# Will this change to a Trainium2 kernel pass its check?

The kernel runs 4 model parts in a row (eva02, gmlpl, whispd, pythia410) on the 8 cores of one Trainium2 chip. It is written with Tile and Bass and kept as a source tree under src/, which a build step joins into one file. The check builds it, runs it in the instruction-level simulator with the race detector on, and compares the outputs with a reference. The source before the change passes.

## The change

~~~diff
--- a/src/pythia410/steps.py
+++ b/src/pythia410/steps.py
@@ -5,14 +5,17 @@
 def turn_keys(env, k, p, chunks, banks=(4, 6), on_act=(1,)):
     with Section(env, f"pythia_keys_{chunks[0]}") as s:
         cache.turn_keys(env, s, p, k, chunks, banks, on_act)
+        warm(env, s, k, 3)
 def tokens(env, k, p, y, idle=0):
     with Section(env, "pythia_in") as s:
         warm(env, s, k, idle)
         u = project.enter(env, s, p, k, y, 0)
-        env.fill.put(s, 2) or warm(env, s, k, 8)
+        env.fill.put(s, 2, (7, 5))
+        warm(env, s, k, 3)
         prime(env, s, k, Act.Gelu_apprx_tanh)
         ha, hm = project.activations(env, s, p, k, (4, 6), u)
-        env.fill.put(s, 1) or warm(env, s, k, 2)
+        env.fill.put(s, 1)
+        warm(env, s, k, 2)
         t = project.qkv(env, s, p, k, 2, ha)
         up = output.up(env, s, p, 3, hm)
         got = project.rotate(env, s, p, 2, t)
--- a/src/whispd/cross_attention.py
+++ b/src/whispd/cross_attention.py
@@ -3,6 +3,7 @@
 from src.common.arena import BF16
 from src.common.env import AX
 from src.common.section import wait
+from src.common.warm import warm
 from src.whispd import config as c
 def attend(env, s, p, k, queries):
     nc, a = env.nc, env.arena
@@ -15,6 +16,7 @@
         for i in range(2):
             mm = nc.tensor.matmul(a.pair(h, 384, c.T)[:, i, :], lhsT=p.q[g][r:r + 64, :], rhs=p.ckt[g][r:r + 64, i * 384:(i + 1) * 384], start=True, stop=True)
         scored.append(s.pe(mm))
+    warm(env, s, k, 2)
     env.fill.put(s, 1, hold=True)
     for h in range(c.HEADS):
         ps = a.pair(h, 384, c.T)
--- a/src/whispd/self_attention.py
+++ b/src/whispd/self_attention.py
@@ -29,7 +29,7 @@
         wait(nc.tensor, keys, queries)
         nc.tensor.matmul(banks[h], lhsT=k.half[:], rhs=p.mask[:], start=True, stop=False)
         scored.append(s.pe(nc.tensor.matmul(banks[h], lhsT=p.q[g][r:r + 64, :c.HALF], rhs=p.kt[g][r:r + 64, :], start=False, stop=True)))
-    warm(env, s, k, 3)
+    warm(env, s, k, 5)
     neg, tot = p.neg[:c.HALF, :], p.sum[:c.HALF, :]
     wait(nc.vector, scored[1])
     t01 = s.dve(nc.vector.tensor_reduce(out=neg[:, 0:2], in_=a.pair(0, c.T, c.HALF), axis=AX.X, op=Alu.max, negate=True))
--- a/src/whispd/steps.py
+++ b/src/whispd/steps.py
@@ -20,7 +20,7 @@
 def self_attend(env, k, p):
     with Section(env, "whisp_self") as s:
         ready = turn(env, s, p, k, p.xn, p.ht, (4, 6), "g_a", "b_a", None)
-        warm(env, s, k, 3)
+        warm(env, s, k, 4)
         s.keep(ready, p.xn)
         prime(env, s, k, Act.Exp)
         got = self_attention.project(env, s, p, k, ready)
@@ -40,6 +40,7 @@
         s.keep(ticks[-1], p.mixt, p.wo)
         t = norm_sum(env, s, p.ln[1], ps, ticks, p.hi, p.xn)
         env.fill.put(s, 2, (7, 5))
+        warm(env, s, k, 2)
         ready = turn(env, s, p, k, p.xn, p.ht, (4, 6), "g_c", "b_c", t)
         low = low_part(env, s, ps, p.hi, p.lo)
         s.keep(ready, p.xn)
@@ -58,6 +59,7 @@
         def beside():
             prime(env, s, k, Act.Gelu_apprx_tanh)
             env.fill.put(s, 2, (7, 6))
+            warm(env, s, k, 3)
         t = cross_attention.join(env, s, p, beside)
         u = cross_attention.turn_mix(env, s, p, k, 4, t)
         ticks = back(env, s, ps, p.cmixt, p.wco, u)
@@ -72,10 +74,11 @@
     with Section(env, "whisp_ffn") as s:
         warm(env, s, k, idle)
         ready = turn(env, s, p, k, p.xn, p.ht, (4, 6), "g_m", "b_m", None)
+        warm(env, s, k, 3)
         s.keep(s.now("pe"), p.xn)
         prime(env, s, k, Act.Gelu_apprx_tanh)
         hid = ffn.up(env, s, p, (0, 1, 2), ready)
-        warm(env, s, k, 1)
+        warm(env, s, k, 2)
         ffn.down_partial(env, s, p, 2, hid, ready)
         s.keep(hid, env.arena.pairs[0], env.arena.pairs[1])
 def seed_finish(env, k, p):
~~~

## Review

The change adds or lengthens warm calls and replaces two "or warm" fallbacks after env.fill.put. The question is which bank warm writes, what it waits on, and what put does with hold and the bank tuple.

~~~text
$ cat -n src/common/warm.py | sed -n '1,70p'
1	from src.common.section import wait
2	BANK = 7
3	def warm(env, s, k, n):
4	    if not n:
5	        return None
6	    from_ident = k.ident[:].unsqueeze(1).to_broadcast([128, 4, 128])
7	    wait(env.nc.tensor, s.used.get(BANK))
8	    for _ in range(n):
9	        mm = env.nc.tensor.matmul(env.arena.bank(BANK), lhsT=k.ident[:], rhs=from_ident, start=True, stop=True)
10	    t = s.pe(mm)
11	    s.keep(t, k.ident, *env.arena.homes([BANK]))
12	    return t
13	def prime(env, s, k, func):
14	    wait(env.nc.scalar, s.primed)
15	    s.primed = s.act(env.nc.scalar.activation(out=k.prime[:], in_=k.ones[:, :1], func=func))
16	    s.keep(s.primed, k.prime, k.ones)
17	class Fill:
18	    def __init__(self, env):
19	        self.env, self.first, self.left, self.held = env, [], [], []
20	    def add(self, work, needs=False):
21	        self.left.append((work, needs))
22	    def urge(self, work):
23	        self.first.append((work, False))
24	    def put(self, s, n=1, banks=(BANK,), hold=False):
25	        found = bool(self.first or self.left)
26	        for i in range(min(n, len(self.first) + len(self.left))):
27	            bank = banks[i % len(banks)]
28	            work, needs = (self.first or self.left).pop(0)
29	            self.settle(s, None if needs else bank)
30	            wait(self.env.nc.tensor, *(s.used.values() if needs else [s.used.get(bank)]))
31	            body = work(s, bank)
32	            next(body)
33	            self.held.append((bank, body))
34	            if not hold:
35	                self.settle(s, bank)
36	        return found
37	    def settle(self, s, bank=None):
38	        for held in [h for h in self.held if bank in (None, h[0])]:
39	            self.held.remove(held)
40	            try:
41	                next(held[1])
42	            except StopIteration as stop:
43	                s.used[held[0]] = stop.value
44	                s.keep(stop.value, *self.env.arena.homes([held[0]]))
~~~

warm writes only bank 7 in these lines, waits on s.used.get(7) and does not record itself in s.used; put with hold leaves its body unsettled. Candidate hazards: scores or outputs living in bank 7, missing s.used entries, kept tiles. What lies in bank 7 around the new warm in cross_attention?

~~~text
$ cat -n src/whispd/cross_attention.py | sed -n '1,80p'
1	from concourse.mybir import AluOpType as Alu
2	from concourse.mybir import ActivationFunctionType as Act
3	from src.common.arena import BF16
4	from src.common.env import AX
5	from src.common.section import wait
6	from src.whispd import config as c
7	def attend(env, s, p, k, queries):
8	    nc, a = env.nc, env.arena
9	    stats = p.pay[:, c.COLS // 2:]
10	    out = a.bank(6, c.COLS, c.T).rearrange("p (h e) -> p h e", h=c.HEADS)
11	    scored, expd, turned, copied, valued = [], [], [], [], []
12	    wait(nc.tensor, queries)
13	    for h in range(c.HEADS):
14	        g, r = c.head_rows(h)
15	        for i in range(2):
16	            mm = nc.tensor.matmul(a.pair(h, 384, c.T)[:, i, :], lhsT=p.q[g][r:r + 64, :], rhs=p.ckt[g][r:r + 64, i * 384:(i + 1) * 384], start=True, stop=True)
17	        scored.append(s.pe(mm))
18	    env.fill.put(s, 1, hold=True)
19	    for h in range(c.HEADS):
20	        ps = a.pair(h, 384, c.T)
21	        wait(nc.vector, scored[h])
22	        top = s.dve(nc.vector.tensor_reduce(out=stats[:, h:h + 1], in_=ps, axis=AX.XY, op=Alu.max, negate=True))
23	        wait(nc.scalar, top)
24	        expd.append(s.act(nc.scalar.activation(out=p.cp[h][:].rearrange("p (i n) -> p i n", i=2), in_=ps, func=Act.Exp, bias=stats[:, h:h + 1], accum_out=stats[:, 3 + h:4 + h])))
25	    env.fill.settle(s)
26	    def turn(h):
27	        pt = a.bank16(2 * h, c.ST * c.T).rearrange("p (s t) -> p s t", s=c.ST)
28	        wait(nc.tensor, expd[h])
29	        for i in range(c.ST):
30	            tr = nc.tensor.transpose(pt[:, i, :], p.cp[h][:, i * 128:(i + 1) * 128], k.ident[:c.T, :c.T])
31	        turned.append(s.pe(tr))
32	        wait(nc.vector, turned[h], valued[h - 2] if h > 1 else None)
33	        copied.append(s.dve(nc.vector.tensor_copy(p.cpt[h % 2][:], pt)))
34	    def values(h):
35	        wait(nc.tensor, copied[h])
36	        for i in range(c.ST):
37	            mm = nc.tensor.matmul(out[:, h, :], lhsT=p.cpt[h % 2][:, i, :], rhs=p.cv[:, i, h * 64:(h + 1) * 64], start=i == 0, stop=i == c.ST - 1)
38	        valued.append(s.pe(mm))
39	    turn(0), turn(1), values(0), turn(2), values(1), values(2)
40	    wait(nc.vector, expd)
41	    r = s.dve(nc.vector.reciprocal(p.sum[:], stats[:, 3:6]))
42	    wait(nc.vector, r, valued[-1])
43	    done = s.dve(nc.vector.tensor_tensor(out=p.pay[:, :c.COLS // 2].bitcast(BF16).rearrange("p (h e) -> p h e", h=c.HEADS), in0=out, in1=p.sum[:].unsqueeze(2).to_broadcast([c.T, c.HEADS, 64]), op=Alu.mult))
44	    s.keep(valued[-1], *p.q, *p.ckt, p.cv, *p.cp, *p.cpt, k.ident)
45	    s.keep(done, p.pay, p.sum, *a.pairs[:4])
46	    return done
47	def join(env, s, p, beside):
48	    nc = env.nc
49	    stats = p.pays[:, :, c.COLS // 2:].rearrange("p (i j) s -> p i j s", i=2)
50	    neg, tot = stats[:, :, :, 0:3], stats[:, :, :, 3:6]
51	    view = lambda i, n: p.fm[:, i, :n * 12].rearrange("p (i j s) -> p i j s", i=n, j=4)
52	    low, w, den = view(0, 1), view(1, 2), view(2, 1)
53	    both = [c.OWN, 2, 4, 3]
54	    def dve(inst):
55	        t = s.dve(inst)
56	        wait(nc.vector, t)
57	        return t
58	    dve(nc.vector.tensor_tensor(out=low, in0=neg[:, 0:1], in1=neg[:, 1:2], op=Alu.min))
59	    t = dve(nc.vector.tensor_tensor(out=w, in0=low.to_broadcast(both), in1=neg, op=Alu.subtract))
60	    wait(nc.scalar, t)
61	    wait(nc.vector, s.act(nc.scalar.activation(out=p.fm[:, 1, :], in_=p.fm[:, 1, :], func=Act.Exp)))
62	    beside()
63	    dve(nc.vector.tensor_tensor(out=w, in0=w, in1=tot, op=Alu.mult))
64	    dve(nc.vector.tensor_tensor(out=den, in0=w[:, 0:1], in1=w[:, 1:2], op=Alu.add))
65	    dve(nc.vector.reciprocal(p.fm[:, 3, :12], p.fm[:, 2, :12]))
66	    dve(nc.vector.tensor_tensor(out=w, in0=w, in1=view(3, 1).to_broadcast(both), op=Alu.mult))
67	    for i in range(2):
68	        share = p.fm[:, 1, i * 12:(i + 1) * 12].rearrange("p (j h) -> p j h", j=4).unsqueeze(3).to_broadcast([c.OWN, 4, 3, 64])
69	        heads = p.pays[:, 4 * i:4 * i + 4, :c.COLS // 2].bitcast(BF16).rearrange("p j (h e) -> p j h e", h=3)
70	        t = s.dve(nc.vector.tensor_tensor(out=p.cmix[:, i, :].rearrange("p (j h e) -> p j h e", j=4, h=3), in0=heads, in1=share, op=Alu.mult))
71	    wait(nc.vector, t)
72	    done = s.dve(nc.vector.tensor_tensor(out=p.cmix[:, 0, :], in0=p.cmix[:, 0, :], in1=p.cmix[:, 1, :], op=Alu.add))
73	    s.keep(done, p.pays, p.fm)
74	    return done
75	def turn_mix(env, s, p, k, bank, ready, free=None):
76	    nc = env.nc
77	    ps = env.arena.bank16(bank, c.KT * c.OWN).rearrange("p (k t) -> p k t", k=c.KT)
78	    wait(nc.tensor, ready, free)
79	    for kt in range(c.KT):
80	        tr = nc.tensor.transpose(ps[:, kt, :], p.cmix[:, 0, kt * 128:(kt + 1) * 128], k.ident[:c.OWN, :c.OWN])
~~~

s.used and s.keep belong to Section. The question is how keep, used and pe counts behave in section.py when a later keep names the same home.

~~~text
$ cat -n src/common/section.py | sed -n '1,80p'
1	from collections import namedtuple
2	Tick = namedtuple("Tick", "line n")
3	class Line:
4	    def __init__(self, tc, name, step=1):
5	        self.sem, self.step, self.n = tc.alloc_semaphore(name), step, 0
6	    def mark(self, inst):
7	        inst.then_inc(self.sem, self.step)
8	        self.n += self.step
9	        return Tick(self, self.n)
10	    @property
11	    def now(self):
12	        return Tick(self, self.n)
13	def flat(ticks):
14	    for t in ticks:
15	        if isinstance(t, (list, tuple)) and not isinstance(t, Tick):
16	            yield from flat(t)
17	        elif t is not None:
18	            yield t
19	def wait(engine, *ticks):
20	    top = {}
21	    for t in flat(ticks):
22	        if t.n > top.get(t.line, 0):
23	            top[t.line] = t.n
24	    for line, n in top.items():
25	        engine.wait_ge(line.sem, n)
26	class Section:
27	    def __init__(self, env, name):
28	        self.env, self.name, self.done = env, name, {}
29	        self.lines, self.kept, self.used, self.primed = env.lines, {}, {}, None
30	    def __enter__(self):
31	        for line in self.lines.values():
32	            line.n = 0
33	        self.guard = self.env.tc.tile_critical(name=self.name, done=self.done)
34	        self.guard.__enter__()
35	        return self
36	    def __exit__(self, *error):
37	        if error[0] is None:
38	            self.env.fill.settle(self)
39	            for (_, line), (tensor, n) in self.kept.items():
40	                self.done.setdefault((line.sem, n), []).append(tensor[:])
41	            for line in self.lines.values():
42	                if line.n:
43	                    self.done.setdefault((line.sem, line.n), [])
44	        return self.guard.__exit__(*error)
45	    def pe(self, inst):
46	        return self.lines["pe"].mark(inst)
47	    def act(self, inst):
48	        return self.lines["act"].mark(inst)
49	    def dve(self, inst):
50	        return self.lines["dve"].mark(inst)
51	    def pool(self, inst):
52	        return self.lines["pool"].mark(inst)
53	    def now(self, name):
54	        return self.lines[name].now
55	    def keep(self, ticks, *tensors):
56	        for tick in flat([ticks]):
57	            for tensor in tensors:
58	                key = tensor.name, tick.line
59	                if tick.n > self.kept.get(key, (None, 0))[1]:
60	                    self.kept[key] = tensor, tick.n
~~~

In cross_attention the c.HEADS scores sit in a.pair(h) and the values output in a.bank(6), so whether bank 7 is free depends on the arena's pair numbering. The question is which pair and home the arena gives bank 7, and how banks are declared.

~~~text
$ cat -n src/common/arena.py | sed -n '1,60p'
1	from concourse import mybir
2	BF16, F32, U8 = mybir.dt.bfloat16, mybir.dt.float32, mybir.dt.uint8
3	WIDTH = {BF16: 2, F32: 4, U8: 1}
4	BASE = 16512
5	TOP = 229312
6	HOME = (0, 0, 1, 1, 2, 2, 3, 4)
7	class Zone:
8	    def __init__(self, nc, name, start, end):
9	        self.nc, self.name, self.start, self.end, self.at, self.high = nc, name, start, end, start, start
10	    def take(self, name, shape, dtype=BF16):
11	        size = WIDTH[dtype]
12	        for n in shape[1:]:
13	            size *= n
14	        size = (size + 31) // 32 * 32
15	        assert self.at + size <= self.end, f"zone {self.name}: {name} needs {size} bytes, {self.end - self.at} left"
16	        tensor = self.nc.alloc_sbuf_tensor_at(name, list(shape), dtype, offset=self.at)
17	        self.at += size
18	        self.high = max(self.high, self.at)
19	        return tensor
20	    def rewind(self, to=None):
21	        self.at = self.start if to is None else to
22	class Arena:
23	    def __init__(self, nc, zones):
24	        self.nc = nc
25	        assert nc.sbuf_base <= BASE
26	        self.slab = nc.alloc_sbuf_tensor("arena", [128, TOP - nc.sbuf_base], U8)
27	        at, self.zones = BASE, {}
28	        for name, size in zones:
29	            self.zones[name] = Zone(nc, name, at, at + size)
30	            at += size
31	        assert at <= TOP, f"zones reach {at - TOP} bytes past the end"
32	        self.pairs = [nc.alloc_psum_tensor(f"banks{i}", [128, 1 + (i < 3), 512], F32) for i in range(5)]
33	    def __getitem__(self, name):
34	        return self.zones[name]
35	    def homes(self, banks):
36	        return [self.pairs[i] for i in sorted({HOME[b] for b in banks})]
37	    def bank(self, i, n=512, rows=128):
38	        return self.pairs[HOME[i]][:rows, i % 2 if i < 6 else 0, :n]
39	    def bank16(self, i, n=1024, rows=128):
40	        return self.pairs[HOME[i]][:].bitcast(BF16)[:rows, i % 2 if i < 6 else 0, :n]
41	    def pair(self, i, n=512, rows=128):
42	        return self.pairs[i][:rows, :, :n]
~~~

HOME in arena.py line 6 sends bank 7 to pairs[4], bank 6 to pairs[3]; keep holds the largest tick per tensor and line. The pythia change appends warm to turn_keys and makes the two fallback warms in tokens unconditional. How do the pythia steps use bank 7?

~~~text
$ cat -n src/pythia410/steps.py | sed -n '1,60p'
1	from concourse.mybir import ActivationFunctionType as Act
2	from src.common.section import Section
3	from src.common.warm import prime, warm
4	from src.pythia410 import attention, cache, output, project
5	def turn_keys(env, k, p, chunks, banks=(4, 6), on_act=(1,)):
6	    with Section(env, f"pythia_keys_{chunks[0]}") as s:
7	        cache.turn_keys(env, s, p, k, chunks, banks, on_act)
8	def tokens(env, k, p, y, idle=0):
9	    with Section(env, "pythia_in") as s:
10	        warm(env, s, k, idle)
11	        u = project.enter(env, s, p, k, y, 0)
12	        env.fill.put(s, 2) or warm(env, s, k, 8)
13	        prime(env, s, k, Act.Gelu_apprx_tanh)
14	        ha, hm = project.activations(env, s, p, k, (4, 6), u)
15	        env.fill.put(s, 1) or warm(env, s, k, 2)
16	        t = project.qkv(env, s, p, k, 2, ha)
17	        up = output.up(env, s, p, 3, hm)
18	        got = project.rotate(env, s, p, 2, t)
19	        output.gelu(env, s, p, 3, up)
20	        prime(env, s, k, Act.Exp)
21	        attention.place(env, s, p, k, 4, got, ha)
22	def attend(env, k, p):
23	    with Section(env, "pythia_attend") as s:
24	        output.down(env, s, p, 0, 0, None)
25	        x, y = attention.weights(env, s, p, k, (5, 6, 2), None, lambda: output.down(env, s, p, 0, 1, None))
26	        output.attention(env, s, p, 0, attention.values(env, s, p, k, (4, 5), x, y))
27	def finish(env, k, p, idle=0):
28	    with Section(env, "pythia_out") as s:
29	        warm(env, s, k, idle)
30	        output.finish(env, s, p, k, 1)
31	def store(env, p):
32	    env.nc.sync.dma_start(out=env.outs[3][:, :], in_=p.y[:])
~~~

turn_keys has a banks parameter defaulting to (4, 6), and a warm after it would write bank 7. Which lines in src/ call or define turn_keys, and with which banks?

~~~text
$ grep -rnE 'turn_keys|tokens\(|feed_forward|env\.fill|fill\.(add|urge)|idle=' src
src/gmlpl/steps.py:15:def project_in(env, k, p, wave, idle=0, main=True):
src/gmlpl/steps.py:44:        env.fill.put(s, 1)
src/gmlpl/steps.py:46:        env.fill.put(s, 3, (7, 3, 2))
src/gmlpl/pieces.py:10:            env.fill.add(lambda s, bank, kt=kt: self.turn(s, bank, kt))
src/gmlpl/pieces.py:12:            env.fill.add(lambda s, bank, i=i: self.gate(s, bank, i), needs=i == 0)
src/gmlpl/pieces.py:14:            env.fill.add(lambda s, bank, m=m: self.main(s, bank, m))
src/gmlpl/pieces.py:68:            fill.add(lambda s, bank, m=m: self.mix(s, bank, m))
src/gmlpl/pieces.py:71:                fill.add(lambda s, bank, i=i, h=h: self.partial(s, bank, i, h), needs=i + h == 0)
src/schedule.py:45:    Source(env, w, k, env.fill)
src/schedule.py:97:    down.down(env.fill)
src/schedule.py:113:    down.rest(env.fill)
src/schedule.py:135:    pythia.turn_keys(env, k, q, pcache.CHUNKS[:3])
src/schedule.py:138:        whisp.feed_forward(env, k, w)
src/schedule.py:142:        pythia.turn_keys(env, k, q, pcache.CHUNKS[3:], (4, 5), (0, 1, 2))
src/schedule.py:149:    GmlpPieces(env, g, k, gb).output(env.fill)
src/schedule.py:152:        pythia.tokens(env, k, q, w.y)
src/schedule.py:153:        eva.pieces(env, len(env.fill.left))
src/schedule.py:173:        stream, env.fill = Stream(env), Fill(env)
src/common/section.py:38:            self.env.fill.settle(self)
src/whispd/source.py:8:            fill.add(lambda s, bank, kt=kt: self.turn(s, bank, kt))
src/whispd/source.py:11:                fill.add(lambda s, bank, g=g, h=h: self.keys(s, bank, g, h), needs=g + h == 0)
src/whispd/source.py:13:            fill.add(lambda s, bank, i=i: self.values(s, bank, i))
src/whispd/plan.py:43:        self.tokens(env, k)
src/whispd/plan.py:44:    def tokens(self, env, k):
src/whispd/steps.py:11:def enter_rows(env, k, p, bias, pair, idle=0):
src/whispd/steps.py:19:        env.fill.put(s, len(env.fill.left), (7, 5))
src/whispd/steps.py:42:        env.fill.put(s, 2, (7, 5))
src/whispd/steps.py:54:        env.fill.put(s, 2, (7, 6))
src/whispd/steps.py:60:            env.fill.put(s, 2, (7, 6))
src/whispd/steps.py:66:        env.fill.put(s, len(env.fill.left), (6, 7))
src/whispd/steps.py:71:def feed_forward(env, k, p, idle=0):
src/whispd/cross_attention.py:18:    env.fill.put(s, 1, hold=True)
src/whispd/cross_attention.py:25:    env.fill.settle(s)
src/pythia410/steps.py:5:def turn_keys(env, k, p, chunks, banks=(4, 6), on_act=(1,)):
src/pythia410/steps.py:7:        cache.turn_keys(env, s, p, k, chunks, banks, on_act)
src/pythia410/steps.py:8:def tokens(env, k, p, y, idle=0):
src/pythia410/steps.py:12:        env.fill.put(s, 2) or warm(env, s, k, 8)
src/pythia410/steps.py:15:        env.fill.put(s, 1) or warm(env, s, k, 2)
src/pythia410/steps.py:27:def finish(env, k, p, idle=0):
src/pythia410/attention.py:14:    env.fill.put(s, 1) or warm(env, s, k, 3)
(56 lines in all)
~~~

turn_keys takes its default banks (4, 6) at schedule.py line 135 and is passed (4, 5) at line 142. The tokens change sends a fill piece to bank 5, and qkv receives 2; pair 2 contains bank 5: what does qkv write and wait on?

~~~text
$ cat -n src/pythia410/project.py | sed -n '1,80p'
1	from concourse.mybir import AluOpType as Alu
2	from concourse.mybir import ActivationFunctionType as Act
3	from src.common.norm import row_apply, row_stats
4	from src.common.section import wait
5	from src.pythia410 import config as c
6	def enter(env, s, p, k, y, pair, free=None):
7	    nc = env.nc
8	    ps = env.arena.pair(pair, 512, c.B)
9	    pick = k.ident[:96, 48:96]
10	    wait(nc.tensor, free)
11	    t0 = s.pe(nc.tensor.matmul(ps[:, 0, :], lhsT=pick, rhs=y[:, 0:512], start=True, stop=True))
12	    nc.tensor.matmul(ps[:, 1, 0:256], lhsT=pick, rhs=y[:, 512:768], start=True, stop=True)
13	    t1 = s.pe(nc.tensor.matmul(ps[:, 1, 256:512], lhsT=pick, rhs=y[:, 0:256], start=True, stop=True))
14	    t = row_stats(env, s, p.ln, [(ps[:, h, :], tick) for h, tick in enumerate((t0, t1))], c.EPS)
15	    for h in range(2):
16	        wait(nc.scalar, p.ln.read[h])
17	        copied = s.act(nc.scalar.copy(p.x[:, h * 512:(h + 1) * 512], ps[:, h, :]))
18	    done = row_apply(env, s, p.ln, p.xn[:], p.x[:], [t, copied])
19	    s.keep(t1, y)
20	    s.keep(copied, env.arena.pairs[pair])
21	    s.keep(done, p.x)
22	    return done
23	def activations(env, s, p, k, banks, ready, free=None):
24	    nc = env.nc
25	    out = []
26	    wait(nc.tensor, ready, free)
27	    for bank in banks:
28	        ps = env.arena.bank16(bank, c.KT * c.B).rearrange("p (k b) -> p k b", k=c.KT)
29	        for kt in range(c.KT):
30	            tr = nc.tensor.transpose(ps[:, kt, :], p.xn[:, kt * 128:(kt + 1) * 128], k.ident[:c.B, :c.B])
31	        t = s.pe(tr)
32	        if bank == banks[0]:
33	            shape = [128, c.KT, c.B]
34	            wait(nc.vector, t)
35	            for i, (n, op) in enumerate((("g_a", Alu.mult), ("b_a", Alu.add))):
36	                u = s.dve(nc.vector.tensor_tensor(out=p.ha[:], in0=p.ha[:] if i else ps, in1=p.cols.block(n, c.KT).unsqueeze(2).to_broadcast(shape), op=op))
37	                wait(nc.vector, u)
38	        else:
39	            wait(nc.scalar, t)
40	            for kt in range(c.KT):
41	                u = s.act(nc.scalar.activation(out=p.hm[:, kt, :], in_=ps[:, kt, :], func=Act.Identity, scale=p.cols("g_m", kt), bias=p.cols("b_m", kt)))
42	        out.append(u)
43	        s.keep(u, *env.arena.homes([bank]))
44	    s.keep(t, p.xn, k.ident)
45	    return out
46	def qkv(env, s, p, k, bank, ready, free=None):
47	    nc = env.nc
48	    ps = env.arena.bank(bank, 3 * c.COLS, c.B)
49	    wait(nc.tensor, free)
50	    nc.tensor.matmul(ps, lhsT=k.ones[:, :c.B], rhs=p.bqkv[:].rearrange("p a n -> p (a n)"), start=True, stop=False)
51	    wait(nc.tensor, ready)
52	    for kt in range(c.KT):
53	        mm = nc.tensor.matmul(ps, lhsT=p.ha[:, kt, :], rhs=p.wqkv[:, kt].rearrange("p a n -> p (a n)"), start=False, stop=kt == c.KT - 1)
54	    t = s.pe(mm)
55	    s.keep(t, p.ha, p.wqkv, p.bqkv, k.ones)
56	    return t
57	def rotate(env, s, p, bank, t):
58	    nc, n = env.nc, c.ROT
59	    ps = env.arena.bank(bank, 3 * c.COLS, c.B)
60	    heads = ps[:, 0:256].rearrange("p (h e) -> p h e", h=4)
61	    out = p.qkv[:, 0:2, :].rearrange("p a (h e) -> p (a h) e", h=2)
62	    lo, hi = heads[:, :, 0:n], heads[:, :, n:2 * n]
63	    wait(nc.vector, t)
64	    for i, (x, tab) in enumerate(((lo, 0), (hi, 1), (hi, 0), (lo, 1))):
65	        u = s.dve(nc.vector.tensor_tensor(out=p.rt[:, i], in0=x, in1=p.tab[:, tab], op=Alu.mult))
66	    wait(nc.vector, u)
67	    s.dve(nc.vector.tensor_tensor(out=out[:, :, 0:n], in0=p.rt[:, 0], in1=p.rt[:, 1], op=Alu.subtract))
68	    rot = s.dve(nc.vector.tensor_tensor(out=out[:, :, n:2 * n], in0=p.rt[:, 2], in1=p.rt[:, 3], op=Alu.add))
69	    wait(nc.scalar, u)
70	    s.act(nc.scalar.mul(out[:, 0:2, 2 * n:], heads[:, 0:2, 2 * n:], 0.125))
71	    s.act(nc.scalar.copy(out[:, 2:4, 2 * n:], heads[:, 2:4, 2 * n:]))
72	    rest = s.act(nc.scalar.copy(p.qkv[:, 2, :], ps[:, 256:384]))
73	    s.keep(rest, *env.arena.homes([bank]))
74	    s.keep(rot, p.rt, p.tab)
75	    return [rot, rest]
~~~

At schedule.py line 149 the fill pieces are added by GmlpPieces.output before tokens: how do the sections order?

~~~text
$ cat -n src/schedule.py | sed -n '85,164p'
85	        eva.finish_last(env, last)
86	        m.gather(eb.st_rows[:], STATS)
87	    with meet(env, "a", ga.st_all[:]) as m:
88	        gmlp.project_in(env, k, g, "a", main=False)
89	        m.gather(ga.st_rows[:], STATS)
90	    wenter.residual_rows(env, w)
91	    eva.store(env, ea)
92	    pload.down(env, q, stream, 0)
93	    wload.output_weights(env, w, stream, "o", after=ga.st_all)
94	    gmlp.project_main(env, k, g, "a")
95	    eva.collect_hidden(env, k, e, "b")
96	    down = EvaPieces(env, e, k, eb)
97	    down.down(env.fill)
98	    with meet(env, "a", w.land[:, 0, :], ga.land[:], w.xb[:], env.y1[0:2], eb.land[:, 0:2, :], w.mg[:]) as m:
99	        gmlp.mix(env, k, g, lambda s: normalize(env, s, eb, None))
100	        m.scatter(g.part3[:], whisp.TO_OWNERS, a=wc.OWN)
101	        gmlp.partials(env, k, g)
102	        m.scatter(ga.part[:], a=16)
103	        whisp.enter_rows(env, k, w, g.bout, 1)
104	        m.gather(w.y1[:], whisp.TO_ALL)
105	        eva.pieces(env, 2, (7, 5))
106	        gmlp.finish(env, k, g, "a", ea.out, 1)
107	        m.gather(ga.out[:], TO_DRAM, a=16)
108	        pload.keys(env, q, stream, pcache.CHUNKS[:3], after=w.xb)
109	        whisp.self_norm(env, k, w)
110	        m.scatter(eb.part[:, 0:2, :], a=16)
111	        whisp.self_attend(env, k, w)
112	        m.gather(w.mix[:], STATS)
113	    down.rest(env.fill)
114	    enter = Enter(env, g, k, gb)
115	    with meet(env, "a", gb.rows[:], w.pays[:]) as m:
116	        norm = OwnNorm(env, gb)
117	        eva.finish(env, k, e, "b", 2, norm)
118	        whisp.cross_enter(env, k, w, lambda s: norm.apply(s, eb.out, None))
119	        m.gather(gb.xn[:], SPREAD, a=16)
120	        whisp.cross_attend(env, k, w)
121	        m.scatter(w.pay[:], "R (S a) n -> S a R n", a=wc.OWN)
122	    wload.output_weights(env, w, stream, "co", after=w.mixt)
123	    pload.keys(env, q, stream, pcache.CHUNKS[3:])
124	    pload.attention_weights(env, q, stream, after=w.pays)
125	    pload.down(env, q, stream, 1)
126	    with meet(env, "a", w.xn[:], gb.st_all[:], eb.land[:, 2:3, :]) as m:
127	        whisp.join(env, k, w, enter)
128	        m.gather(w.xn2[:], whisp.TO_ALL)
129	        m.gather(gb.st_rows[:], STATS)
130	        m.scatter(eb.part[:, 2:3, :], a=16)
131	    pload.up(env, q, stream, after=w.xn)
132	    pload.bias_rows(env, q, stream)
133	    gmlp.store(env, ga)
134	    eva.columns(env, k, q.cols)
135	    pythia.turn_keys(env, k, q, pcache.CHUNKS[:3])
136	    pcache.clear(env, q)
137	    with meet(env, "a", w.land[:, 0, :], w.y[:]) as m:
138	        whisp.feed_forward(env, k, w)
139	        m.scatter(w.pd[:], whisp.TO_OWNERS, a=wc.OWN)
140	        whisp.seed_finish(env, k, w)
141	        gmlp.norm_gate(env, k, g, "b")
142	        pythia.turn_keys(env, k, q, pcache.CHUNKS[3:], (4, 5), (0, 1, 2))
143	        whisp.finish(env, k, w)
144	        m.gather(w.y2own[:], whisp.TO_ALL)
145	    pload.values(env, q, stream, 0, after=w.y)
146	    pload.values(env, q, stream, 1)
147	    eva.finish_rest(env, k, e, 1)
148	    pcache.tables(env, q)
149	    GmlpPieces(env, g, k, gb).output(env.fill)
150	    eva.pieces(env, 3)
151	    with meet(env, "a", gb.land[:], env.y0[2:5], q.land[:, 0, :], env.y1[2:4], q.y[:]) as m:
152	        pythia.tokens(env, k, q, w.y)
153	        eva.pieces(env, len(env.fill.left))
154	        m.scatter(gb.part[:], a=16)
155	        m.gather(eb.out[:], TO_DRAM, a=16)
156	        pythia.attend(env, k, q)
157	        m.scatter(q.part[:], whisp.TO_OWNERS, a=pc.OWN)
158	        whisp.store(env, w)
159	        eva.store(env, eb)
160	        gmlp.finish(env, k, g, "b", eb.out, 2)
161	        m.gather(gb.out[:], TO_DRAM, a=16)
162	        pythia.finish(env, k, q)
163	        m.gather(q.yown[:], whisp.TO_ALL)
164	    gmlp.store(env, gb)
~~~

qkv writes bank(2), which arena.py line 38 places in pairs[1], so it does not meet bank 5; Section ticks follow program order. Whether a fill piece in bank 5 has a late reader depends on the piece bodies, mix and partial in gmlpl/pieces.py. Which engine reads the bank after the next() in settle, which tick does each piece return, and do two pieces share a scratch tile that the old common bank 7 serialized?

~~~text
$ cat -n src/gmlpl/pieces.py | sed -n '72,110p'
72	    def mix(self, s, bank, m):
73	        nc, p, w = self.nc, self.p, self.w
74	        t0, t1, last = w.tokens.start, w.tokens.stop, w.tiles[-1]
75	        ps = self.env.arena.bank(bank, t1 - t0)
76	        nc.tensor.matmul(ps, lhsT=self.k.ones[:], rhs=p.bpos[:, t0:t1], start=True, stop=False)
77	        for j in range(last + 1):
78	            lo = max(t0, j * 128)
79	            mm = nc.tensor.matmul(ps[:, lo - t0:], lhsT=p.v[j][:, m * 128:(m + 1) * 128], rhs=p.wt[:, j, lo:t1], start=False, stop=j == last)
80	        t = s.pe(mm)
81	        yield
82	        wait(nc.vector, t)
83	        u = s.dve(nc.vector.tensor_tensor(out=w.u[:, m, :], in0=ps, in1=w.u[:, m, :], op=Alu.mult))
84	        s.keep(t, *p.v[:last + 1], p.wt, p.bpos, self.k.ones)
85	        s.keep(u, w.u)
86	        return u
87	    def partial(self, s, bank, i, h):
88	        nc, p, w, cols = self.nc, self.p, self.w, slice(h * 384, (h + 1) * 384)
89	        ps = self.env.arena.bank(bank, 384)
90	        for m in range(c.CK):
91	            mm = nc.tensor.matmul(ps, lhsT=w.u[:, m, i * 128:(i + 1) * 128], rhs=p.wout[:, m, cols], start=m == 0, stop=m == c.CK - 1)
92	        t = s.pe(mm)
93	        yield
94	        wait(nc.scalar, t)
95	        u = s.act(nc.scalar.copy(w.part[:, i, cols], ps))
96	        s.keep(t, w.u, p.wout)
97	        s.keep(u, w.part)
98	        return u
~~~

mix is read by DVE and partial by ACT, each returned as the bank's tick; mix writes slices of w.u, and partial writes slices of w.part. tokens ends with attention.place in bank 4, and attention.py line 14 has another put with a warm fallback. Which banks do place and weights use, and do they wait on any reader of bank 5?

~~~text
$ cat -n src/pythia410/attention.py | sed -n '1,60p'
1	from concourse.mybir import AluOpType as Alu
2	from concourse.mybir import ActivationFunctionType as Act
3	from src.common.env import AX
4	from src.common.section import wait
5	from src.common.warm import warm
6	from src.pythia410 import config as c
7	def place(env, s, p, k, bank, ready, free=None):
8	    nc = env.nc
9	    ps = env.arena.bank16(bank, 3 * c.B).rearrange("p (a b) -> p a b", a=3)
10	    wait(nc.tensor, ready, free)
11	    for i in range(3):
12	        tr = nc.tensor.transpose(ps[:, i, :], p.qkv[:, i, :], k.ident[:c.B, :c.B])
13	    t = s.pe(tr)
14	    env.fill.put(s, 1) or warm(env, s, k, 3)
15	    flat, step = p.qd[:].rearrange("p b n -> p (b n)"), 2 * c.B + 1
16	    wait(nc.vector, t)
17	    for h in range(2):
18	        rows = slice(64 * h, 64 * h + 64)
19	        s.dve(nc.vector.tensor_copy(flat[rows, h * c.B:h * c.B + (c.B - 1) * step + 1:step], ps[rows, 0, :]))
20	    u = s.dve(nc.vector.tensor_copy(p.kt[:, :, c.PAST], ps[:, 1, :]))
21	    wait(nc.scalar, u)
22	    v = s.act(nc.scalar.copy(p.vt[:], ps[:, 2, :]))
23	    s.keep(t, p.qkv, k.ident)
24	    s.keep(u, p.qd, p.kt)
25	    s.keep(v, p.vt, *env.arena.homes([bank]))
26	def weights(env, s, p, k, banks, ready, beside, free=None):
27	    nc, n = env.nc, 2 * c.B
28	    ps = env.arena.bank(banks[0], c.KEYS, n)
29	    wait(nc.tensor, ready, free)
30	    for b in range(c.B):
31	        mm = nc.tensor.matmul(ps, lhsT=p.qd[:, b, :], rhs=p.kt[:, b, :], start=b == 0, stop=b == c.B - 1)
32	    t = s.pe(mm)
33	    s.keep(t, p.qd, p.kt)
34	    wait(nc.vector, t)
35	    wait(nc.scalar, s.dve(nc.vector.tensor_reduce(out=p.neg[:], in_=ps, axis=AX.X, op=Alu.max, negate=True)))
36	    e = s.act(nc.scalar.activation(out=p.p[:], in_=ps, func=Act.Exp, bias=p.neg[:], accum_out=p.sum[:]))
37	    s.keep(e, p.neg, *env.arena.homes(banks[:1]))
38	    wait(nc.vector, e)
39	    wait(nc.vector, s.dve(nc.vector.reciprocal(p.sum[:], p.sum[:])))
40	    u = s.dve(nc.vector.tensor_scalar(out=p.p[:], in0=p.p[:], scalar1=p.sum[:], scalar2=None, op0=Alu.mult))
41	    beside()
42	    pt, pn = env.arena.bank16(banks[1], n), env.arena.bank16(banks[2], n, 1)
43	    wait(nc.tensor, u)
44	    t0 = s.pe(nc.tensor.transpose(pt, p.p[:, 0:c.PAST], k.ident[:n, :n]))
45	    t1 = s.pe(nc.tensor.transpose(pn, p.p[:, c.PAST:c.KEYS], k.ident[:n, :n]))
46	    wait(nc.vector, t0)
47	    x = s.dve(nc.vector.tensor_copy(p.pt[:], pt))
48	    wait(nc.scalar, t1)
49	    y = s.act(nc.scalar.copy(p.pn[:], pn))
50	    s.keep(t1, p.p, k.ident)
51	    s.keep(x, p.sum, *env.arena.homes(banks[1:2]))
52	    s.keep(y, *env.arena.homes(banks[2:3]))
53	    return x, y
54	def values(env, s, p, k, banks, ready, new_ready):
55	    nc = env.nc
56	    ps = env.arena.bank(banks[0], 2 * c.B).rearrange("p (b h) -> p b h", h=2)
57	    new = env.arena.bank(banks[1], 2 * c.B)
58	    wait(nc.tensor, ready)
59	    for b in range(c.B):
60	        part, at = divmod(b, c.SPLIT[0])
~~~

place transposes into bank 4. schedule.py lines 140 to 143 place turn_keys between seed_finish and finish. Which bank does seed_finish leave accumulating, and could the new warm write it?

~~~text
$ cat -n src/whispd/steps.py | sed -n '81,110p'
81	def seed_finish(env, k, p):
82	    with Section(env, "whisp_seed") as s:
83	        eye = k.ident[:c.OWN, :c.OWN]
84	        t = seed_rows(env, s, env.arena.pair(0, 384, c.OWN), [(k.ones[:, :c.OWN], p.brow[2]), (eye, p.oh), (eye, p.ol)])
85	        s.keep(t, p.oh, p.ol, p.brow[2], k.ident, k.ones, env.arena.pairs[0])
86	def finish(env, k, p):
87	    nc, a = env.nc, env.arena
88	    with Section(env, "whisp_out") as s:
89	        ps = a.pair(0, 384, c.OWN)
90	        ticks = add_rows(env, s, k, ps, p.land, 1, c.OWN)
91	        s.keep(ticks[-1], p.land, k.picks[c.OWN][0])
92	        wait(nc.vector, ticks[0])
93	        x = s.dve(nc.vector.tensor_copy(p.y2own[:, 0:384], ps[:, 0, :]))
94	        wait(nc.scalar, ticks[1])
95	        y = s.act(nc.scalar.copy(p.y2own[:, 384:768], ps[:, 1, :]))
96	        s.keep([x, y], p.y2own, a.pairs[0])
97	def store(env, p):
98	    env.nc.sync.dma_start(out=env.outs[2][:, :], in_=p.y[:])
~~~

seed_finish leaves its sum in pair 0 (steps.py lines 84 to 85), which a warm in bank 7 cannot touch.

## Verdict

1. The change adds warm matmuls and moves the second piece put in tokens from bank 7 to bank 5.
2. Bank 7 overwrite: warm waits on s.used.get(7) (warm.py 7), and put without hold settles first (lines 34-35, 43). cross_attention warms before its held put at line 18. Its scores are in pairs 0 to 2, its output in bank 6; HOME (arena.py 6) gives bank 7 its own pairs[4]. turn and ffn.up in feed_forward are given banks 4, 6 and 0 to 2.
3. Bank 5: enter uses pair 0, activations 4 and 6, qkv 2, up 3, place 4, so bank 5 is unshared in pythia_in. mix and partial return their reader's tick (gmlpl/pieces.py 83-86, 95-98); settle keeps pairs[2] under it, so pythia_attend, which uses bank 5, is ordered.
4. turn_keys: its banks are (4, 6) or (4, 5). The seed held across the second call is in pair 0 (whispd/steps.py 84). warm keeps k.ident and pairs[4].
5. Deadlock and counts: warm waits only for ticks already marked; pe adds one tick per warm and __exit__ lists the final count. Put counts are unchanged.
6. Weightiest: bank 5 reuse, closed by step 3. Bodies of gmlpl norm_gate and eva finish_rest were not read; a value carried in bank 7 there is unlikely, and that stays open.

Forecast: passes.

## The check

~~~text
tile_stack_eva02_gmlpl_whispd_pythia410.py: 50 modules, 2739 lines
Relative error of output 0 in the simulator: 5.331e-03
Relative error of output 1 in the simulator: 6.434e-03
Relative error of output 2 in the simulator: 7.829e-03
Relative error of output 3 in the simulator: 8.284e-03
1 passed
~~~

## What the pass rests on

The check passed, with relative errors from 5.331e-03 to 8.284e-03, which agrees with the forecast passes. The patch deletes warm.py line 7, the wait that the new warms after put share. Does the race detector then report an unordered access to bank 7?

In warm.py line 7 the PE waits for s.used.get(BANK), the tick of the DVE or ACT read that empties a fill piece from bank 7. In tokens, the second piece goes to bank 5 and only settles there, so nothing else printed makes PE wait for the DVE or ACT read of the first piece before warm(env, s, k, 3) overwrites bank 7. Without the wait, a warm matmul and that read are unordered: the run should stop with a RaceCondition on PSUM tensor banks4, at this warm or another one that follows a put.

~~~diff
--- a/src/common/warm.py
+++ b/src/common/warm.py
@@ -4,7 +4,6 @@
     if not n:
         return None
     from_ident = k.ident[:].unsqueeze(1).to_broadcast([128, 4, 128])
-    wait(env.nc.tensor, s.used.get(BANK))
     for _ in range(n):
         mm = env.nc.tensor.matmul(env.arena.bank(BANK), lhsT=k.ident[:], rhs=from_ident, start=True, stop=True)
     t = s.pe(mm)
~~~

Data race: the detector should report a RaceCondition between a PE matmul of warm writing banks4 and an ACT or DVE read of a fill piece in bank 7. The build itself should still succeed.

~~~text
tile_stack_eva02_gmlpl_whispd_pythia410.py: 50 modules, 2738 lines
E   concourse.bass_interp.WorkerRaceCondition: Worker process crashed during simulation: 1 (exit code 1), 2 (exit code 1), 3 (exit code 1), 4 (exit code 1), 5 (exit code 1), 6 (exit code 1), 7 (exit code 1), 8 (exit code 1)
E   Worker 1 raised bass_rust.PsumBankConflict: PSUM bank conflict (core 0): Activation READ(banks4) and the earlier PE WRITE(banks4) both use PSUM bank 7, partitions 0-31, and nothing orders them: the earlier instruction is PE instruction #228 and engine Activation is only synchronized with PE instructions through #226. Two engines may not access one 2048-byte PSUM bank within the same 32-partition quadrant at the same time, reads included and whether or not their bytes overlap (here partitions 0-127 on PE and 0-127 on Activation): the bank is one single-ported RAM per partition and the hardware does not arbitrate. On trn2 the NEFF runs to completion and NRT reports TRAINIUM_NC_ERROR_TYPE_PSUM_COLLISION (NRT_EXEC_COMPLETED_WITH_ERR, code 1004), a colliding read can return corrupted data and a colliding Activation or DVE write is mostly dropped; measured for every pairing of a PE write, an Activation read or write and a DVE read or write in one block, clean across quadrants and across banks. Order the two with a semaphore wait, or put them on different banks. (neuron-cc's scheduler f
E   Prior Instruction I-973 :  PE Matmult out=[dt.float32@banks4_set:[[512, 128], [1, 512]]] in=[dt.bfloat16@timed_kernel/ident_96_set:[[128, 128], [0, 4], [1, 128]], dt.bfloat16@timed_kernel/ident_96_set:[[128, 128], [1, 128]]] start_tensor_calc=True stop_tensor_calc=True tile_size=(128, 128) tile_position=(0, 0)  layer=timed_kernel
E   Current Instruction I-968 : ACT TensorCopy wait:S[line_pe]>=45 out=[dt.bfloat16@timed_kernel/e_part_a_174_set+1024:[[2048, 128], [1, 512]]] in=[dt.float32@banks4_set:[[512, 128], [1, 512]]]  update:S[line_act]++1 layer=timed_kernel
E   Prior WRITE AP: PhysicalAccessPattern(ap=[[512, 128], [1, 512]], offset=0, dtype=dt.float32, dynamic_ap_info=None, memref='banks4', memsetref='banks4_set', shape_register=None, bass_ap=None)
E   Current READ AP: PhysicalAccessPattern(ap=[[512, 128], [1, 512]], offset=0, dtype=dt.float32, dynamic_ap_info=None, memref='banks4', memsetref='banks4_set', shape_register=None, bass_ap=None)
E   Prior Instruction Traceback:
E     File "test_sim_stack_eva02_gmlpl_whispd_pythia410.py", line 1161, in test_tile_stack_eva02_gmlpl_whispd_pythia410
E       _rtest()
E     File "test_sim_stack_eva02_gmlpl_whispd_pythia410.py", line 867, in test_tile_stack_eva02_gmlpl_whispd_pythia410
E       _ret = tile_stack_eva02_gmlpl_whispd_pythia410_kernel(tc, ins, outs)
E     File "src/main.py:9, in tile_stack_eva02_gmlpl_whispd_pythia410_kernel
E       schedule__run(tc, ins, outs)
E     File "src/schedule.py:178, in schedule__run
E       schedule__program(env, k, stream, e, g, w, q)
E     File "src/schedule.py:48, in schedule__program
E       eva02_steps__attend(env, pipe, 4, turn_over=True)
E     File "src/eva02/steps.py:63, in eva02_steps__attend
E       pipe.turn_over()
E     File "src/eva02/attention.py:137, in turn_over
E       common_warm__warm(self.env, self.s, self.k, 4)
E     File "src/common/warm.py:8, in common_warm__warm
E       mm = env.nc.tensor.matmul(env.arena.bank(common_warm__BANK), lhsT=k.ident[:], rhs=from_ident, start=True, stop=True)
E   Current Instruction Traceback:
E     File "test_sim_stack_eva02_gmlpl_whispd_pythia410.py", line 1161, in test_tile_stack_eva02_gmlpl_whispd_pythia410
E       _rtest()
E     File "test_sim_stack_eva02_gmlpl_whispd_pythia410.py", line 867, in test_tile_stack_eva02_gmlpl_whispd_pythia410
E       _ret = tile_stack_eva02_gmlpl_whispd_pythia410_kernel(tc, ins, outs)
E     File "src/main.py:9, in tile_stack_eva02_gmlpl_whispd_pythia410_kernel
E       schedule__run(tc, ins, outs)
E     File "src/schedule.py:178, in schedule__run
E       schedule__program(env, k, stream, e, g, w, q)
E     File "src/schedule.py:48, in schedule__program
E       eva02_steps__attend(env, pipe, 4, turn_over=True)
E     File "src/eva02/steps.py:63, in eva02_steps__attend
E       pipe.turn_over()
E     File "src/eva02/attention.py:136, in turn_over
E       self.env.fill.put(self.s, 2, (7, 6))
E     File "src/common/warm.py:34, in put
E       self.settle(s, bank)
...
E       next(held[1])
E     File "src/eva02/attention.py:100, in out
E       u = s.dve(nc.vector.tensor_copy(w.part[:, slot, cols], ps)) if on_dve else s.act(nc.scalar.copy(w.part[:, slot, cols], ps))
E   (The other workers' errors are in this exception's `raised`, and on stderr.)
1 failed
~~~

## Why

In src/common/warm.py, line 7 makes PE wait on s.used.get(BANK) before warm overwrites bank 7 (tensor banks4). When a fill piece there settles, line 43 sets that entry to the tick the piece returns, which for mix and partial marks the DVE or ACT read of the bank. The added warms call this same function, and the changed kernel passed. With line 7 deleted, worker 1 raised PsumBankConflict: nothing ordered the ACT read from the put at src/eva02/attention.py line 136 against the PE write of the warm at line 137. That code lies outside the change, so the runs bear out the wait but isolate neither an added warm nor bank 5 in tokens.

In these runs, warm's overwrite of bank 7 after a fill piece held with PE waiting for that piece's reader, and failed in turn_over without that wait.

Read before the verdict: src/common/warm.py:1-70, src/whispd/cross_attention.py:1-80, src/common/section.py:1-80, src/common/arena.py:1-60, src/pythia410/steps.py:1-60, src/pythia410/project.py:1-80, src/schedule.py:85-164, src/gmlpl/pieces.py:72-110, src/pythia410/attention.py:1-60, src/whispd/steps.py:81-110.
